# Will this change to a Trainium2 kernel pass its check?

The kernel runs 3 model parts in a row (lintf, moonenc, read2) on the 8 cores of one Trainium2 chip. It is written with Tile and Bass and kept as a source tree under src/, which a build step joins into one file. The check builds it, runs it in the instruction-level simulator with the race detector on, and compares the outputs with a reference. The source before the change passes.

## The change

~~~diff
--- a/src/lintf/program.py
+++ b/src/lintf/program.py
@@ -1,6 +1,7 @@
 from src.common import banks, exchange, warm
 from src.common.names import AF
-from src.lintf import merge, mix, mlp, norm1, project
+from src.lintf import late, merge, mix, mlp, norm1, project
+from src.lintf.config import LATE_WINDOWS
 from src.moonenc import program as moonenc
 from src.moonenc.project import tables
 from src.read2 import fill
@@ -95,7 +96,8 @@
     K.act.preload_act_table(AF.Exp)
     mlp.bias(K)
     mlp.total(K, 0)
-    fill.window(K, WINDOWS["part"])
+    K.pe.wait_ge(K.lm.pa, 2)
+    late.window(K, LATE_WINDOWS[0])
     for p in (1, 2, 3):
         mlp.total(K, p)
 
--- a/src/moonenc/program.py
+++ b/src/moonenc/program.py
@@ -20,7 +20,6 @@
     K.pool.sem_inc(T.vec, 1)
     for e in (K.pe, K.act, K.dve):
         e.wait_ge(T.vec, 6)
-    fill.wait_all(K, K.pe, WINDOWS["part"].stop)
     for l in range(2):
         if l == 0:
             x, moved = lintf_mlp.result(K)
@@ -29,8 +28,7 @@
             normed.centered(K, mlp.result(K), T.dvA, T.poA, C.DV_A)
         project.scaled(K, l)
         if l == 0:
-            late.window(K, LC.LATE_WINDOWS[0])
-            spin(4, 2)
+            spin(4, 5)
         else:
             fill.turns(K, WINDOWS["norm1"])
             spin(2, 1)
--- a/src/order.py
+++ b/src/order.py
@@ -6,10 +6,10 @@
 OWN = ("l.xo", "m.cos", "m.sin")
 REST = (
     ("lm", "land_mix", 16), ("lm", "out_mix", 16), "r.tab0",
-    ("lm", "land_h3", 16), ("lm", "out_h", 64), "r.tab1", "m.wq0", "m.wk0", "m.wv0",
-    ("lm", "land_p3", 16), ("lm", "out_p", 64), "m.wo0", "m.up00", "m.up01", "m.b_up0",
-    ("mm", "land_qkv0", 16), ("mm", "out_qkv0", 32), "m.dn00", "m.dn01", "m.wq1", "m.wk1", "m.wv1",
-    ("mm", "land_mix0", 16), ("mm", "out_mix0", 16), "r.tab2", "r.tab3",
+    ("lm", "land_h3", 16), ("lm", "out_h", 64), "m.wq0", "m.wk0", "m.wv0", "m.up00", "m.up01", "m.b_up0",
+    ("lm", "land_p3", 16), ("lm", "out_p", 64), "m.wo0", "r.tab1",
+    ("mm", "land_qkv0", 16), ("mm", "out_qkv0", 32), "m.dn00", "m.dn01", "r.tab2",
+    ("mm", "land_mix0", 16), ("mm", "out_mix0", 16), "m.wq1", "m.wk1", "m.wv1", "r.tab3",
     ("mm", "peC", 4), "m.wo1", ("mm", "peC", 9), "m.up10", "m.up11", "m.b_up1",
     ("mm", "land_qkv1", 16), ("mm", "out_qkv1", 32), "m.dn10", "m.dn11", "r.g_m", "r.g_out", "r.tab4",
     ("mm", "land_mix1", 16), ("mm", "out_mix1", 16), "r.gate", "r.up", "r.wd", "r.tab5",
--- a/src/read2/config.py
+++ b/src/read2/config.py
@@ -5,15 +5,14 @@
 SLOT = (2, 1, 3, 0, 4, 5)
 _WINDOWS = {
     "h": ((5, "dve"), (6, "dve"), (7, "dve"), (4, "act")),
-    "part": ((5, "act"), (6, "dve"), (3, "act")),
-    "mix0": ((2, "dve"),),
+    "mix0": ((2, "dve"), (3, "dve")),
     "norm1": ((5, "dve"), (6, "dve")),
     "qkv1": ((7, "act"), (0, "dve"), (1, "act")),
     "v1": ((4, "dve"),),
     "second1": ((7, "act"), (0, "dve")),
-    "h1": ((5, "act"), (7, "dve"), (6, "act"), (4, "dve"), (3, "act")),
+    "h1": ((5, "act"), (7, "dve"), (6, "act"), (4, "dve"), (3, "act"), (5, "dve")),
     "pt": ((6, "act"), (7, "dve"), (3, "act"), (2, "dve")),
-    "h2": ((6, "act"), (4, "dve"), (5, "act"), (7, "dve"), (3, "act")),
+    "h2": ((6, "act"), (4, "dve"), (5, "act"), (7, "dve"), (3, "act"), (6, "dve")),
 }
 _BLOCKS = [(g, b) for g in range(6) for b in range(4)]
 UNITS = _BLOCKS[:12] + [(0, 4), (1, 4), (2, 4)] + _BLOCKS[12:16] + [(3, 4)] + _BLOCKS[16:20] + [(4, 4)] + _BLOCKS[20:] + [(5, 4)]
~~~

## Review

The diff moves late.window(K, LATE_WINDOWS[0]) out of src/moonenc/program.py into src/lintf/program.py behind a wait on K.lm.pa, and drops fill.wait_all there. This look, from the moonenc hunk, asks what stands around those calls and which other waits and fills follow them.

~~~text
$ cat -n src/moonenc/program.py | sed -n '1,80p'
1	from src.common import banks, warm
2	from src.lintf import config as LC
3	from src.lintf import late
4	from src.lintf import mlp as lintf_mlp
5	from src.moonenc import attend, mlp, normed, project
6	from src.moonenc import config as C
7	from src.read2 import fill
8	from src.read2.config import WINDOWS
9	def prepare(K):
10	    K.pool.memset(K.m.hM[96:, 3, :], 1.0).then_inc(K.mm.vec, 1)
11	    for n, t in enumerate((K.m.qT, K.m.kT)):
12	        K.pool.wait_ge(K.mm.vec, 3 + n)
13	        K.pool.memset(t[:], 0.0).then_inc(K.mm.vec, 1)
14	def run(K):
15	    M, T = K.m, K.mm
16	    def spin(bank, count):
17	        warm.spin(K.pe, K.c.ident, banks.bank(K.pairs, bank), count)
18	    for n, sends in (("ready", 1), ("mix", 1), ("h", 4)):
19	        K.pool.wait_ge(getattr(K.lm, "out_" + n), 16 * sends)
20	    K.pool.sem_inc(T.vec, 1)
21	    for e in (K.pe, K.act, K.dve):
22	        e.wait_ge(T.vec, 6)
23	    fill.wait_all(K, K.pe, WINDOWS["part"].stop)
24	    for l in range(2):
25	        if l == 0:
26	            x, moved = lintf_mlp.result(K)
27	            normed.centered(K, [(x, (K.lm.sm, 1))], T.dvA, T.poA, 0, moved)
28	        else:
29	            normed.centered(K, mlp.result(K), T.dvA, T.poA, C.DV_A)
30	        project.scaled(K, l)
31	        if l == 0:
32	            late.window(K, LC.LATE_WINDOWS[0])
33	            spin(4, 2)
34	        else:
35	            fill.turns(K, WINDOWS["norm1"])
36	            spin(2, 1)
37	        ready = [(T.dvA, 3)] if l == 0 else [(T.dvA, C.DV_A + 4), (T.acA, C.AC_A + 1)]
38	        normed.turned(K, M.hT, C.GAIN + 2 * l, 0, T.peA, T.acA, l * C.PE_A, *ready)
39	        if l:
40	            mlp.kept(K)
41	        spin(2 if l else 4, 2)
42	        project.sums(K, l)
43	        project.turn_by_position(K, l)
44	        if l == 0:
45	            late.window(K, LC.LATE_WINDOWS[1])
46	            late.send(K, 0)
47	            late.wait_all(K, K.pe, LC.LATE_WINDOWS[1].stop)
48	        else:
49	            fill.free(K)
50	            fill.out(K, WINDOWS["norm1"], "dve")
51	            K.pe.wait_ge(T.acC, C.AC_C)
52	            fill.window(K, WINDOWS["qkv1"])
53	            K.pe.wait_ge(T.acA, project.base_ac(l) + C.AC_A)
54	            fill.window(K, WINDOWS["v1"])
55	            fill.wait_all(K, K.pe, WINDOWS["v1"].stop)
56	        attend.run(K, l)
57	        if l == 0:
58	            late.window(K, LC.LATE_WINDOWS[2])
59	            fill.window(K, WINDOWS["mix0"])
60	            mlp.merge(K, l, lambda: (late.window(K, LC.LATE_WINDOWS[3]), spin(0, 5), fill.wait_all(K, K.pe, WINDOWS["mix0"].stop)))
61	            late.send(K, 1)
62	            late.wait_all(K, K.pe, 12)
63	        else:
64	            late.total(K, 1)
65	            mlp.merge(K, l, lambda: (fill.turns(K, WINDOWS["second1"]), spin(5, 3)))
66	            fill.out(K, WINDOWS["second1"], "act")
67	            fill.out(K, WINDOWS["second1"], "dve")
68	        mlp.hidden(K, l)
69	        fill.wait_all(K, K.pe, WINDOWS["second1" if l else "mix0"].stop)
70	        mlp.second(K, l)
~~~

Lines 45-69 show a fill.wait_all at line 60 in the lambda handed to mlp.merge, and that late.window for windows 1-3 still runs in moonenc. The mix0 window now includes bank 3. This look, from the name late in the diff, asks what late.window touches: banks, waits, readers and evacuating engines.

~~~text
$ cat -n src/lintf/late.py | sed -n '1,80p'
1	from src.common import banks, exchange, gaps, mm
2	from src.common.names import AF, OP, P
3	from src.lintf import config as C
4	def columns(n):
5	    return slice(C.NEXT + C.LATE_N * n, C.NEXT + C.LATE_N * (n + 1))
6	def window(K, units):
7	    pe, act, dve, L, M = K.pe, K.act, K.dve, K.l, K.lm
8	    for u in units:
9	        i, at = u // 2, columns(u % 2)
10	        for w in gaps.before(C.LATE, u):
11	            by = C.LATE[w][1]
12	            pe.wait_ge(M.bd if by == "dve" else M.ba, gaps.count(C.LATE, w + 1, by))
13	        acc = banks.bank(K.pairs, C.LATE[u][0])[:, : C.LATE_N]
14	        mm.chain(pe, acc, [(L.hid[:, m, i * P : (i + 1) * P], L.wd[:, m, at]) for m in range(4)]).then_inc(M.bp, 1)
15	        if C.LATE[u][1] == "dve":
16	            dve.wait_ge(M.bp, u + 1)
17	            dve.tensor_copy(L.part[:, i, at], acc).then_inc(M.bd, 1)
18	        else:
19	            act.wait_ge(M.bp, u + 1)
20	            act.activation(L.part[:, i, at], acc, AF.Copy).then_inc(M.ba, 1)
21	def send(K, half):
22	    pool, L, M = K.pool, K.l, K.lm
23	    pool.wait_ge(K.mm.land_qkv0, 16)
24	    pool.wait_ge(M.bd, gaps.count(C.LATE, 6 * half + 6, "dve"))
25	    pool.wait_ge(M.ba, gaps.count(C.LATE, 6 * half + 6, "act"))
26	    tiles, at = slice(3 * half, 3 * half + 3), slice(C.NEXT, C.D)
27	    mark = M.land_b1 if half else M.land_b0
28	    exchange.scatter(pool, L.got[:, tiles, at], L.part[:, tiles, at], mark, M.out_b, "R (S r) i c -> S (R r) i c", r=16)
29	def total(K, pair):
30	    pe, dve, L, M, c = K.pe, K.dve, K.l, K.lm, K.c
31	    pe.wait_ge(M.land_b0, 16)
32	    pe.wait_ge(M.land_b1, 16)
33	    row = slice(C.ROW_D, C.ROW_D + 1)
34	    for n in range(2):
35	        at = columns(n)
36	        pairs = [(c.ones[row, :96], c.rows[row, at])] + [(c.pick[:, 80 - 16 * i : 176 - 16 * i], L.got[:, i, at]) for i in range(6)]
37	        acc = banks.bank(K.pairs, 2 * pair + n)[:96, : C.LATE_N]
38	        mm.chain(pe, acc, pairs).then_inc(M.bs, 1)
39	        dve.wait_ge(M.bs, n + 1)
40	        dve.tensor_tensor(L.y[:, at], acc, L.x2[:, at], OP.add).then_inc(M.y, 1)
41	def wait_all(K, engine, units):
42	    engine.wait_ge(K.lm.bd, gaps.count(C.LATE, units, "dve"))
43	    engine.wait_ge(K.lm.ba, gaps.count(C.LATE, units, "act"))
~~~

The diff names fill.window, fill.wait_all and fill.turns from src/read2, and src/moonenc/program.py also calls fill.out. This look asks how fill places units on banks, what guards each bank and how the semaphores count.

~~~text
$ cat -n src/read2/fill.py | sed -n '1,80p'
1	from src.common import banks, gaps, mm
2	from src.common.names import AF, P
3	from src.common.stream import RING
4	from src.read2 import config as C
5	from src.order import N
6	def wait_all(K, engine, units):
7	    engine.wait_ge(K.rm.fd, gaps.count(C.FILL, units, "dve"))
8	    engine.wait_ge(K.rm.fa, gaps.count(C.FILL, units, "act"))
9	def free(K):
10	    K.pool.wait_ge(K.lm.out_b, 16 * 2)
11	    K.pool.sem_inc(K.mm.vec, 1)
12	    for e in (K.act, K.dve):
13	        e.wait_ge(K.mm.vec, 7)
14	def turns(K, units):
15	    pe, R = K.pe, K.r
16	    for u in units:
17	        g, b = C.UNITS[u]
18	        for w in gaps.before(C.FILL, u):
19	            by = C.FILL[w][1]
20	            pe.wait_ge(K.rm.fd if by == "dve" else K.rm.fa, gaps.count(C.FILL, w + 1, by))
21	        load = N[f"r.tab{g}"]
22	        pe.wait_ge(K.ring[load % RING], 16 * (load // RING + 1))
23	        out = banks.half(K.pairs, C.FILL[u][0])
24	        if b < 4:
25	            pairs = [(out[:, t * P : (t + 1) * P], R.tab[:, g * C.TILES + t, b * P : (b + 1) * P]) for t in range(C.TILES)]
26	        else:
27	            pairs = [(out[64 * (t // 4) : 64 * (t // 4) + 64, (t % 4) * P : (t % 4 + 1) * P], R.tab[:, g * C.TILES + t, 512:]) for t in range(C.TILES)]
28	        mm.turn(pe, K.c.ident, pairs).then_inc(K.rm.fp, 1)
29	def out(K, units, engine):
30	    R = K.r
31	    for u in units:
32	        if C.FILL[u][1] != engine:
33	            continue
34	        g, b = C.UNITS[u]
35	        src = banks.half(K.pairs, C.FILL[u][0])
36	        dst, src = (R.tabT[:, C.SLOT[g], b, :], src) if b < 4 else (R.tab4[:, g, :], src[:, :512])
37	        if engine == "dve":
38	            K.dve.wait_ge(K.rm.fp, u + 1)
39	            K.dve.tensor_copy(dst, src).then_inc(K.rm.fd, 1)
40	        else:
41	            K.act.wait_ge(K.rm.fp, u + 1)
42	            K.act.activation(dst, src, AF.Copy).then_inc(K.rm.fa, 1)
43	def window(K, units):
44	    turns(K, units)
45	    out(K, units, "act")
46	    out(K, units, "dve")
~~~

The lintf hunk puts K.pe.wait_ge(K.lm.pa, 2) and late.window between mlp.total(K, 0) and the totals 1 to 3. This look asks what stands ahead of that place on the engines in src/lintf/program.py.

~~~text
$ cat -n src/lintf/program.py | sed -n '45,115p'
45	    for s in "kq":
46	        project.elu_dve(K, 1, s)
47	    mix.scores(K, 1)
48	    mix.turned_k(K, 1)
49	    mix.outputs(K, 0)
50	    for h in range(2):
51	        mix.masked(K, 1, h)
52	    mix.states(K, 1)
53	    mix.divided(K, 0)
54	    spin(7, 1)
55	    mix.outputs(K, 1)
56	    mix.divided(K, 1)
57	    mix.turned(K, 0)
58	    merge.residual(K)
59	    spin(5, 2)
60	    mix.turned(K, 1)
61	    mix.send(K)
62	def run(K):
63	    def spin(bank, count):
64	        warm.spin(K.pe, K.c.ident, banks.bank(K.pairs, bank), count)
65	    start(K)
66	    spin(4, 15)
67	    heads(K, spin)
68	    merge.columns(K)
69	    spin(3, 8)
70	    merge.sums(K)
71	    spin(2, 10)
72	    merge.normed(K)
73	    merge.turned(K)
74	    merge.spread(K)
75	    merge.in_two(K)
76	    tables(K)
77	    moonenc.prepare(K)
78	    K.act.preload_act_table(AF.Gelu_apprx_tanh)
79	    spin(4, 2)
80	    fill.window(K, WINDOWS["h"])
81	    fill.wait_all(K, K.pe, WINDOWS["h"].stop)
82	    mlp.up(K, 0)
83	    mlp.up(K, 1)
84	    for i in (0, 1):
85	        mlp.down(K, i)
86	    mlp.send(K, 0)
87	    mlp.up(K, 2)
88	    mlp.up(K, 3)
89	    for i in (2, 3):
90	        mlp.down(K, i)
91	    mlp.send(K, 1)
92	    for i in (4, 5):
93	        mlp.down(K, i)
94	        mlp.send(K, i - 2)
95	    K.act.preload_act_table(AF.Exp)
96	    mlp.bias(K)
97	    mlp.total(K, 0)
98	    fill.window(K, WINDOWS["part"])
99	    for p in (1, 2, 3):
100	        mlp.total(K, p)
~~~

src/read2/fill.py lines 14-28 showed that fill.turns guards a bank through gaps.before and waits on ring loads, and lines 6-8 that fill.wait_all makes an engine wait on the fill counts; late.window at lines 6-20 of src/lintf/late.py reads L.hid and L.wd and writes L.part, after the change for window 0 ahead of the mm.vec gate of src/moonenc/program.py lines 18-22. This look, from names in the order.py hunk, asks how src/order.py numbers loads and what each entry waits on.

~~~text
$ cat -n src/order.py | sed -n '1,60p'
1	EARLY = ("l.g_a", "l.b_a", "l.g_m", "l.b_m", "l.b_mup", "m.g_a0", "m.g_m0", "m.g_a1", "m.g_m1")
2	FIRST = (
3	    "l.x0", "l.x1", "l.x2", "l.x3", "l.b_k", "l.b_q", "l.wk", "l.wq", "l.x4", "l.b_v", "l.wv", "l.x5",
4	    "l.b_o", "l.wo0", "l.wo1", "l.wu0", "l.wu1", "l.wd", "l.b_mdown", "m.b_dn",
5	)
6	OWN = ("l.xo", "m.cos", "m.sin")
7	REST = (
8	    ("lm", "land_mix", 16), ("lm", "out_mix", 16), "r.tab0",
9	    ("lm", "land_h3", 16), ("lm", "out_h", 64), "r.tab1", "m.wq0", "m.wk0", "m.wv0",
10	    ("lm", "land_p3", 16), ("lm", "out_p", 64), "m.wo0", "m.up00", "m.up01", "m.b_up0",
11	    ("mm", "land_qkv0", 16), ("mm", "out_qkv0", 32), "m.dn00", "m.dn01", "m.wq1", "m.wk1", "m.wv1",
12	    ("mm", "land_mix0", 16), ("mm", "out_mix0", 16), "r.tab2", "r.tab3",
13	    ("mm", "peC", 4), "m.wo1", ("mm", "peC", 9), "m.up10", "m.up11", "m.b_up1",
14	    ("mm", "land_qkv1", 16), ("mm", "out_qkv1", 32), "m.dn10", "m.dn11", "r.g_m", "r.g_out", "r.tab4",
15	    ("mm", "land_mix1", 16), ("mm", "out_mix1", 16), "r.gate", "r.up", "r.wd", "r.tab5",
16	)
17	N = {name: n for n, name in enumerate(EARLY + FIRST + OWN + tuple(x for x in REST if isinstance(x, str)))}
~~~

src/order.py lines 7-16 show REST as loads between semaphore gates; the change puts m.up00, m.up01 and m.b_up0 after lm.out_h but before lm.land_p3, and shifts m.wq1 after mm.out_mix0. This grep asks where those weights, L.part, L.hid, R.tab and the lm semaphores are placed, and which banks the tables LATE, FILL or DOWN name.

~~~text
$ grep -rnE '"?(part|got|hid|tab|tabT|tab4|wd|up0|up|hM|wq1?)"?[,:=] ?\(?.*[0-9]{3,}|LATE(_WINDOWS)? ?=|FILL ?=|RING ?=|\b(TOTAL|DOWN|SUMS?)\w* ?= ?|_WINDOWS ?=|\.pa\b|def (place|alloc|at)\b' src
src/common/arena.py:9:      ("wo", 16384), ("mlp", 16384), ("qkv", 8192), ("x", 12288), ("norm", 12288), ("hid", 6144), ("keep", 28256)])
src/common/banks.py:2:def place(nc):
src/common/stream.py:1:RING = 16
src/read2/config.py:6:_WINDOWS = {
src/read2/config.py:20:FILL = sum(_WINDOWS.values(), ())
src/read2/plan.py:19:        self.tabT = Zone(nc, "mlp", "r", span=span).put("tabT", [P, GROUPS, 4, 1024], BF)
src/read2/plan.py:21:        self.tab4 = z.put("tab4", [P, GROUPS, 512], BF)
src/build.py:181:    def place(name):
src/lintf/config.py:7:LATE = ((5, "act"), (7, "act"), (6, "act"), (5, "act"), (7, "dve"), (6, "act"), (5, "dve"), (7, "dve"), (4, "act"), (5, "dve"), (7, "act"), (6, "act"))
src/lintf/config.py:8:LATE_WINDOWS = (range(0, 3), range(3, 7), range(7, 10), range(10, 12))
src/lintf/mlp.py:6:DOWN = (7, 0, 1)
src/lintf/mlp.py:38:        pe.wait_ge(M.pd if i % 2 else M.pa, (i - 3) // 2 + 1)
src/lintf/mlp.py:46:        act.activation(L.part[:, i, : C.NEXT], acc, AF.Copy).then_inc(M.pa, 1)
src/lintf/mlp.py:51:    pool.wait_ge(M.pa, (i + n) // 2)
src/lintf/project.py:8:SUMS = ({"k": 4, "q": 5, "v": 6}, {"k": 10, "q": 11, "v": 12})
src/lintf/merge.py:21:    vectors.turn(pe, c, up, C.VEC_UP, 1, 512, 4)
src/lintf/plan.py:17:        self.wd = z.put("wd", [P, 4, 1024], BF)
src/lintf/plan.py:20:        self.got = zone("norm").put("got", [P, 6, 1024], BF)
src/lintf/plan.py:21:        self.hid = zone("hid").put("hid", [P, 4, 768], BF)
src/lintf/plan.py:22:        self.part = zone("wo").put("part", [P, 6, 1024], BF)
~~~

The grep placed L.part in zone wo, L.hid in zone hid and L.wd at src/lintf/plan.py lines 17-22, gave LATE banks 5, 7, 6 for window 0, and showed M.pa raised at src/lintf/mlp.py line 46; placement of the moonenc weights stayed unshown. This look asks which banks DOWN and mlp.total use, and what holds bank reuse.

~~~text
$ cat -n src/lintf/mlp.py | sed -n '1,80p'
1	from src.common import banks, exchange, mm
2	from src.common.names import AF, OP, P
3	from src.common.stream import RING
4	from src.lintf import config as C
5	from src.order import N
6	DOWN = (7, 0, 1)
7	def up(K, p):
8	    pe, act, L, M, c = K.pe, K.act, K.l, K.lm, K.c.cols
9	    i, n = C.PIECES[p]
10	    if p == 0:
11	        for load in (N["l.wu0"], N["l.wu1"]):
12	            pe.wait_ge(K.ring[load % RING], 16 * (load // RING + 1))
13	    pe.wait_ge(getattr(M, f"land_h{p}"), 16)
14	    rows = L.h2A[:, 1024 * i : 1024 * (i + n)].rearrange("p (s i j r) -> p j i s r", s=8, i=n, j=8)
15	    for g in (2 * p, 2 * p + 1):
16	        if g >= 3:
17	            pe.wait_ge(M.hid, 2 * (g - 3) + 2)
18	        acc = banks.bank(K.pairs, 4 + g % 3)
19	        for k in range(2):
20	            m = 2 * (g % 2) + k
21	            out = acc[:, k * n * P : (k + 1) * n * P].rearrange("p (i s r) -> p i s r", i=n, r=16)
22	            last = mm.chain(pe, out, [(L.wu[:, j, :].rearrange("p (c m) -> p m c", m=4)[:, m, :], rows[:, j]) for j in range(8)])
23	        last.then_inc(M.up, 1)
24	        act.wait_ge(K.vec, 5)
25	        act.wait_ge(M.up, g + 1)
26	        for k in range(2):
27	            m = 2 * (g % 2) + k
28	            src = acc[:, k * n * P : (k + 1) * n * P]
29	            act.activation(L.hid[:, m, i * P : (i + n) * P], src, AF.Gelu_apprx_tanh, bias=c[:, C.B_UP + m : C.B_UP + m + 1]).then_inc(M.hid, 1)
30	def down(K, i):
31	    pe, act, dve, L, M = K.pe, K.act, K.dve, K.l, K.lm
32	    if i == 0:
33	        pe.wait_ge(K.ring[N["l.wd"] % RING], 16 * (N["l.wd"] // RING + 1))
34	    pe.wait_ge(M.hid, 4 * sum(first <= i for first, _ in C.PIECES))
35	    if i in (1, 2):
36	        pe.wait_ge(M.ac3, 4 + i)
37	    if i >= 3:
38	        pe.wait_ge(M.pd if i % 2 else M.pa, (i - 3) // 2 + 1)
39	    acc = banks.bank(K.pairs, DOWN[i % 3])[:, : C.NEXT]
40	    mm.chain(pe, acc, [(L.hid[:, m, i * P : (i + 1) * P], L.wd[:, m, : C.NEXT]) for m in range(4)]).then_inc(M.dn, 1)
41	    if i % 2 == 0:
42	        dve.wait_ge(M.dn, i + 1)
43	        dve.tensor_copy(L.part[:, i, : C.NEXT], acc).then_inc(M.pd, 1)
44	    else:
45	        act.wait_ge(M.dn, i + 1)
46	        act.activation(L.part[:, i, : C.NEXT], acc, AF.Copy).then_inc(M.pa, 1)
47	def send(K, p):
48	    pool, L, M = K.pool, K.l, K.lm
49	    i, n = C.SENDS[p]
50	    pool.wait_ge(M.pd, (i + n + 1) // 2)
51	    pool.wait_ge(M.pa, (i + n) // 2)
52	    dst, src = L.got[:, i : i + n, : C.NEXT], L.part[:, i : i + n, : C.NEXT]
53	    exchange.scatter(pool, dst, src, getattr(M, f"land_p{p}"), M.out_p, "R (S r) i c -> S (R r) i c", r=16)
54	def bias(K):
55	    pe, M, c = K.pe, K.lm, K.c
56	    pe.wait_ge(K.ring[N["l.b_mdown"] % RING], 16 * (N["l.b_mdown"] // RING + 1))
57	    pe.wait_ge(M.dv3, 10)
58	    pe.wait_ge(M.ac3, 4)
59	    row = slice(C.ROW_D, C.ROW_D + 1)
60	    pe.wait_ge(M.two, 2)
61	    pairs = [(c.ones[row, :96], c.rows[row, : C.NEXT])] + [(c.ident[:96, :96], x[:]) for x in K.l.x2s]
62	    mm.chain(pe, banks.bank(K.pairs, 2)[:96, : C.NEXT], pairs, stop=False)
63	def total(K, p):
64	    pe, L, M = K.pe, K.l, K.lm
65	    i0, n = C.SENDS[p]
66	    pe.wait_ge(getattr(M, f"land_p{p}"), 16)
67	    last = p == len(C.SENDS) - 1
68	    pairs = [(K.c.pick[:, 80 - 16 * i : 176 - 16 * i], L.got[:, i, : C.NEXT]) for i in range(i0, i0 + n)]
69	    m = mm.chain(pe, banks.bank(K.pairs, 2)[:96, : C.NEXT], pairs, start=False, stop=last)
70	    if last:
71	        m.then_inc(M.sm, 1)
72	def result(K):
73	    act, L, M = K.act, K.l, K.lm
74	    acc = banks.bank(K.pairs, 2)[:96, : C.NEXT]
75	    def moved(semaphore, count):
76	        act.wait_ge(semaphore, count)
77	        act.activation(L.y[:, : C.NEXT], acc, AF.Copy).then_inc(M.y, 1)
78	    return acc, moved
~~~

DOWN at line 6 gives i = 3 bank 7, moved by act with M.pa, so pa 2 covers bank 7 for late unit 1; total uses bank 2. Open: early m.up00 and L.part bytes, late window 0 banks 5 to 7 against normed and scaled, bank 3 in mix0, ring numbers. From the plan.py paths, this grep asks which tensors share which zones.

~~~text
$ grep -rnE 'put\("?(tab|wo|up|dn|wq|wk|wv|w|b_|hid|h2|x2|y|hM|kT|qT|k|m)|[zZ]one\(|wo0|up[l0]|up\{|dn\{' src
src/common/consts.py:6:        z = Zone(nc, "const", "c")
src/common/consts.py:9:        self.mask = z.put("mask", [P, P], BF)
src/order.py:4:    "l.b_o", "l.wo0", "l.wo1", "l.wu0", "l.wu1", "l.wd", "l.b_mdown", "m.b_dn",
src/order.py:10:    ("lm", "land_p3", 16), ("lm", "out_p", 64), "m.wo0", "m.up00", "m.up01", "m.b_up0",
src/order.py:17:N = {name: n for n, name in enumerate(EARLY + FIRST + OWN + tuple(x for x in REST if isinstance(x, str)))}
src/moonenc/mlp.py:60:    for name in (f"up{l}0", f"up{l}1", f"b_up{l}"):
src/moonenc/mlp.py:90:        wait_load(K, f"dn{l}{n}")
src/moonenc/plan.py:6:        z = Zone(nc, "turnw", "m")
src/moonenc/plan.py:7:        self.w = {n: z.put("w" + n, [KP, KB, D], BF) for n in "qkvo"}
src/moonenc/plan.py:8:        self.up = z.put("up", [KP + 1, KB, HID], BF)
src/moonenc/plan.py:9:        self.dn = z.put("dn", [P, HB, D], BF)
src/moonenc/plan.py:10:        z = Zone(nc, "wo", "m")
src/moonenc/plan.py:12:        self.mixA = z.put("mixA", [OWN, 8, 52], BF)
src/moonenc/plan.py:14:        z = Zone(nc, "keep", "m", span=21696)
src/moonenc/plan.py:19:        self.hM = z.put("hM", [KP + 1, KB, OWN], BF)
src/moonenc/plan.py:21:        self.qT = z.put("qT", [P, 768], BF)
src/moonenc/plan.py:22:        self.kT = z.put("kT", [P, 768], BF)
src/moonenc/plan.py:30:        self.mix = z.put("mix", [P, 6, 52], BF)
src/moonenc/plan.py:31:        self.mT = z.put("mT", [KP, KB, OWN], BF)
src/moonenc/plan.py:32:        self.hid = z.put("hid", [P, HB, OWN], BF)
src/moonenc/plan.py:33:        self.y = z.put("y", [OWN, D], BF)
src/moonenc/plan.py:36:        self.mv = z.put("mv", [OWN, 2], F32)
src/moonenc/loads.py:21:            out[f"m.up{l}{n}"] = M.up[: C.KP, :, cols], up[:, :, cols]
src/moonenc/loads.py:22:            out[f"m.dn{l}{n}"] = M.dn[:, rows, :], dn[:, rows, :]
src/moonenc/loads.py:23:        out[f"m.b_up{l}"] = M.up[C.KP : C.KP + 1, 3, :], ins["b_up"][l : l + 1, :]
src/read2/plan.py:7:        z = Zone(nc, "read", "r")
src/read2/plan.py:9:        self.wd = z.put("wd", [KP, 2, D], BF)
src/read2/plan.py:13:        self.h2A = z.put("h2A", [P, D], BF)
src/read2/plan.py:17:        self.tab = Zone(nc, "table", "r").put("tab", [P, GROUPS * TILES, D], BF)
src/read2/plan.py:19:        self.tabT = Zone(nc, "mlp", "r", span=span).put("tabT", [P, GROUPS, 4, 1024], BF)
src/read2/plan.py:20:        z = Zone(nc, "wo", "r")
src/read2/plan.py:21:        self.tab4 = z.put("tab4", [P, GROUPS, 512], BF)
src/read2/plan.py:25:        z = Zone(nc, "turnw", "r")
src/read2/plan.py:29:        self.hid = z.put("hid", [P, HID], BF)
src/read2/plan.py:30:        self.hidT = z.put("hidT", [KP, 2, P], BF)
src/read2/plan.py:32:        self.h2 = z.put("h2", [OWN, D], BF)
src/read2/plan.py:33:        self.h2T = z.put("h2T", [P, 5, P], BF)
src/read2/plan.py:39:        self.mv = z.put("mv", [OWN, 2], F32)
src/read2/plan.py:40:        self.ms = z.put("ms", [OWN, 1], F32)
src/read2/plan.py:51:        self.wide = z.put("wide", [OWN, 8, OWN], BF)
(70 lines in all)
~~~

m.up lies in zone turnw after the four weights of src/moonenc/plan.py line 7, and R.tab in zone table; the output was cut before src/lintf. This grep, from zones turnw, table, wo and hid, asks where those zones lie in src/common/arena.py and which lintf tensors share them, to weigh early m.up00, r.tab2 and L.part.

~~~text
$ grep -rnE '"turnw"|"table"|[^Z]zone\("|^ +\("|(L|self)\.(wu|wd|h2A|hA|got|wo|x2|x2s|y|x) = |Zone\(nc, "(wo|norm|hid)"|def before|return .*(max|for w)|def count' src
src/common/arena.py:8:_lay([("const", 6656), ("turnw", 37440), ("table", 55296), ("read", 13120),
src/common/arena.py:9:      ("wo", 16384), ("mlp", 16384), ("qkv", 8192), ("x", 12288), ("norm", 12288), ("hid", 6144), ("keep", 28256)])
src/common/softmax.py:3:    return dve.tensor_reduce(out, scores, AX.XY, OP.max, negate=True)
src/common/gaps.py:1:def count(table, units, engine):
src/common/gaps.py:3:def before(table, u):
src/common/gaps.py:4:    return [w for w in range(u) if table[w][0] == table[u][0]][-1:]
src/order.py:8:    ("lm", "land_mix", 16), ("lm", "out_mix", 16), "r.tab0",
src/order.py:9:    ("lm", "land_h3", 16), ("lm", "out_h", 64), "r.tab1", "m.wq0", "m.wk0", "m.wv0",
src/order.py:10:    ("lm", "land_p3", 16), ("lm", "out_p", 64), "m.wo0", "m.up00", "m.up01", "m.b_up0",
src/order.py:11:    ("mm", "land_qkv0", 16), ("mm", "out_qkv0", 32), "m.dn00", "m.dn01", "m.wq1", "m.wk1", "m.wv1",
src/order.py:12:    ("mm", "land_mix0", 16), ("mm", "out_mix0", 16), "r.tab2", "r.tab3",
src/order.py:13:    ("mm", "peC", 4), "m.wo1", ("mm", "peC", 9), "m.up10", "m.up11", "m.b_up1",
src/order.py:14:    ("mm", "land_qkv1", 16), ("mm", "out_qkv1", 32), "m.dn10", "m.dn11", "r.g_m", "r.g_out", "r.tab4",
src/order.py:15:    ("mm", "land_mix1", 16), ("mm", "out_mix1", 16), "r.gate", "r.up", "r.wd", "r.tab5",
src/moonenc/plan.py:6:        z = Zone(nc, "turnw", "m")
src/moonenc/plan.py:10:        z = Zone(nc, "wo", "m")
src/moonenc/plan.py:16:        self.x = z.put("x", [OWN, D], F32)
src/moonenc/plan.py:33:        self.y = z.put("y", [OWN, D], BF)
src/read2/plan.py:9:        self.wd = z.put("wd", [KP, 2, D], BF)
src/read2/plan.py:13:        self.h2A = z.put("h2A", [P, D], BF)
src/read2/plan.py:17:        self.tab = Zone(nc, "table", "r").put("tab", [P, GROUPS * TILES, D], BF)
src/read2/plan.py:20:        z = Zone(nc, "wo", "r")
src/read2/plan.py:24:        self.y = y[:OWN]
src/read2/plan.py:25:        z = Zone(nc, "turnw", "r")
src/read2/loads.py:5:    table = ins["table"].rearrange("(v p) c -> p v c", p=P)
src/lintf/plan.py:8:        self.x = zone("x").put("x", [P, 6, 1024], BF)
src/lintf/plan.py:9:        self.xh = zone("hid").put("xh", [P, 3, 1024], BF)
src/lintf/plan.py:10:        z = zone("read")
src/lintf/plan.py:11:        self.x2s = [z.put("x2" + n, [96, NEXT], BF) for n in ("hi", "lo")]
src/lintf/plan.py:12:        self.hT = zone("norm").put("hT", [P, 8, 768], BF)
src/lintf/plan.py:13:        z = zone("qkv")
src/lintf/plan.py:15:        self.wo = zone("wo").put("wo", [P, 8, 1024], BF)
src/lintf/plan.py:16:        z = zone("mlp")
src/lintf/plan.py:17:        self.wd = z.put("wd", [P, 4, 1024], BF)
src/lintf/plan.py:18:        self.wu = z.put("wu", [P, 8, 512], BF)
src/lintf/plan.py:19:        self.h2A = zone("x").put("h2A", [P, 6144], BF)
src/lintf/plan.py:20:        self.got = zone("norm").put("got", [P, 6, 1024], BF)
src/lintf/plan.py:21:        self.hid = zone("hid").put("hid", [P, 4, 768], BF)
src/lintf/plan.py:22:        self.part = zone("wo").put("part", [P, 6, 1024], BF)
src/lintf/plan.py:23:        z = zone("keep")
(42 lines in all)
~~~

Arena zones turnw and table show no lintf line among the 40 of 42 printed, R.tab shares none shown, L.wd lies at mlp bytes 0 to 8191. gaps.before gives the last earlier unit on the same bank in the same table. From moonenc/program.py lines 26-60, this grep asks which banks normed, scaled, attend and merge use around late window 0 and mix0.

~~~text
$ grep -rnE 'banks\.|BANK|PAIR|, [0-9]\)\[|^def (centered|scaled|turned|sums|run|merge|kept|hidden|second|result)|^[A-Z_]+ = \(' src/moonenc
src/moonenc/config.py:5:UP = (5, 5, 3)
src/moonenc/config.py:6:ON_ACT = (1, 4)
src/moonenc/mlp.py:22:    return [(slice(n * C.HALF, (n + 1) * C.HALF), banks.bank(K.pairs, k)[: C.OWN, : C.HALF]) for n, k in enumerate(pair)]
src/moonenc/mlp.py:23:def merge(K, l, meanwhile):
src/moonenc/mlp.py:34:        out = banks.half(K.pairs, 6 * n)
src/moonenc/mlp.py:37:        src, dst = banks.half(K.pairs, 6 * n)[: C.KP, : 2 * C.OWN], M.mT[:, 2 * n : 2 * n + 2, :].rearrange("p b t -> p (b t)")
src/moonenc/mlp.py:58:def hidden(K, l):
src/moonenc/mlp.py:62:    warm.spin(pe, K.c.ident, banks.bank(K.pairs, 6), 2)
src/moonenc/mlp.py:65:        acc = banks.bank(K.pairs, 4 + g)
src/moonenc/mlp.py:80:def second(K, l):
src/moonenc/mlp.py:103:def result(K):
src/moonenc/mlp.py:105:def kept(K):
src/moonenc/project.py:15:def scaled(K, l):
src/moonenc/project.py:21:def sums(K, l):
src/moonenc/project.py:26:        out = banks.bank(K.pairs, 2 + n)[: C.OWN, : C.D]
src/moonenc/project.py:43:    v = banks.bank(K.pairs, 4)[: C.OWN, : C.D].rearrange("p (h e) -> p h e", e=C.E)
src/moonenc/plan.py:42:NAMES = ("peA", "acA", "dvA", "poA", "peB", "acB", "dvB", "sc", "mx", "ex", "tn", "evd", "eva", "va", "peC", "acC", "dvC", "poC", "vec")
src/moonenc/normed.py:16:def centered(K, parts, dv, po, dv0, moved=None):
src/moonenc/normed.py:41:def turned(K, out, gain, pair, pe, ac, pe0, *ready):
src/moonenc/normed.py:47:        bank = banks.half(K.pairs, 2 * pair + n)
src/moonenc/normed.py:51:        bank = banks.half(K.pairs, 2 * pair + n)
src/moonenc/normed.py:61:ORDER = (0, 2, 1, 3)
src/moonenc/attend.py:8:    k0, k1, q0, q1 = (banks.half(K.pairs, n)[:52] for n in (4, 5, 7, 6))
src/moonenc/attend.py:15:        dve.wait_ge(T.peB, pe0 + (1, 3, 4)[n])
src/moonenc/attend.py:41:def turned(K, l, i):
src/moonenc/attend.py:48:    out = banks.half(K.pairs, 4 + i % 2)
src/moonenc/attend.py:52:    T, src, dst = K.mm, banks.half(K.pairs, 4 + i % 2)[:, :768], K.m.pT[:, i % 2].rearrange("p t q -> p (t q)")
src/moonenc/attend.py:68:    out = banks.bank(K.pairs, 6)[:, i * 52 : (i + 1) * 52]
src/moonenc/attend.py:76:    out = banks.bank(K.pairs, 6)[:, :312].rearrange("p (i e) -> p i e", e=52)
src/moonenc/attend.py:80:def run(K, l):
src/moonenc/attend.py:82:        warm.spin(K.pe, K.c.ident, banks.bank(K.pairs, 7), count)
src/moonenc/program.py:14:def run(K):
src/moonenc/program.py:17:        warm.spin(K.pe, K.c.ident, banks.bank(K.pairs, bank), count)
~~~

The grep gave banks 0 and 1 to normed.turned at pair 0, banks 2 and up to project.sums, 4 to 7 to attend, so none printed puts 5 to 7 before window 1. src/moonenc/mlp.py line 22 takes its banks from pair, while lines 34 and 37 use 6 * n. This look asks which pair merge uses, and whether its PE writes wait for mix0 bank 3.

~~~text
$ cat -n src/moonenc/mlp.py | sed -n '1,79p'
1	from src.common import banks, mm, norm, warm
2	from src.common.names import AF, OP, P
3	from src.common.stream import RING
4	from src.moonenc import config as C
5	from src.moonenc import normed
6	from src.order import N
7	def wait_load(K, name):
8	    n = N["m." + name]
9	    K.pe.wait_ge(K.ring[n % RING], 16 * (n // RING + 1))
10	def in_two(K, n, *ready):
11	    pool, M, T = K.pool, K.m, K.mm
12	    hi, lo = M.xs[2 * n : 2 * n + 2]
13	    for semaphore, count in ready:
14	        pool.wait_ge(semaphore, count)
15	    pool.tensor_copy(hi[:], M.x[:]).then_inc(T.poC, 1)
16	    pool.wait_ge(T.poC, 2 + 2 * n)
17	    pool.tensor_tensor(lo[:], M.x[:], hi[:], OP.subtract).then_inc(T.poC, 1)
18	def opened(K, n):
19	    K.pe.wait_ge(K.mm.poC, 3 + 2 * n)
20	    return [(K.c.ident[: C.OWN, : C.OWN], x) for x in K.m.xs[2 * n : 2 * n + 2]]
21	def halves(K, pair):
22	    return [(slice(n * C.HALF, (n + 1) * C.HALF), banks.bank(K.pairs, k)[: C.OWN, : C.HALF]) for n, k in enumerate(pair)]
23	def merge(K, l, meanwhile):
24	    pe, act, dve, M, T = K.pe, K.act, K.dve, K.m, K.mm
25	    pe0, ac0, dv0 = l * C.PE_C, l * C.AC_C, l * C.DV_C
26	    sums = halves(K, C.PROJ)
27	    pe.wait_ge(K.lm.y, 3 if l else 1)
28	    opening = opened(K, 1) if l else [(K.c.ident[: C.OWN, : C.OWN], M.x0)]
29	    for at, acc in sums:
30	        mm.chain(pe, acc, [(one, x[:, at]) for one, x in opening], stop=False)
31	    pe.wait_ge(T.land_mix[l], 16)
32	    x = M.mixA[:].rearrange("p s e -> p (s e)").rearrange("p (c b) -> p b c", b=4)
33	    for n in range(2):
34	        out = banks.half(K.pairs, 6 * n)
35	        mm.turn(pe, K.c.ident, [(out[: C.KP, b * C.OWN : (b + 1) * C.OWN], x[:, 2 * n + b, :]) for b in range(2)]).then_inc(T.peC, 1)
36	    for n, engine in enumerate((dve, act)):
37	        src, dst = banks.half(K.pairs, 6 * n)[: C.KP, : 2 * C.OWN], M.mT[:, 2 * n : 2 * n + 2, :].rearrange("p b t -> p (b t)")
38	        engine.wait_ge(T.peC, pe0 + n + 1)
39	        if n == 0:
40	            dve.tensor_copy(dst, src).then_inc(T.dvC, 1)
41	        else:
42	            act.activation(dst, src, AF.Copy).then_inc(T.acC, 1)
43	    wait_load(K, f"wo{l}")
44	    pe.wait_ge(T.dvC, dv0 + 1)
45	    pe.wait_ge(T.acC, ac0 + 1)
46	    for n, (at, acc) in enumerate(sums):
47	        mm.chain(pe, acc, [(M.mT[:, b, :], M.w["o"][:, b, at]) for b in range(C.KB)], start=False).then_inc(T.peC, 1)
48	        dve.wait_ge(T.peC, pe0 + 3 + n)
49	        norm.moments(dve, M.st[:, n : n + 1], acc, C.HALF).then_inc(T.dvC, 1)
50	        act.wait_ge(T.dvC, dv0 + 2 + n)
51	        moved = act.activation(M.x[:, at], acc, AF.Copy)
52	    moved.then_inc(T.acC, 1)
53	    meanwhile()
54	    normed.rows(K, M.x[:], T.dvC, T.poC, l * C.PO_C, dv0 + 2, (T.acC, ac0 + 2))
55	    if l == 0:
56	        in_two(K, 0, (T.acC, ac0 + 2))
57	    normed.turned(K, M.hM, C.GAIN + 2 * l + 1, 1, T.peC, T.acC, pe0 + 4, (T.dvC, dv0 + 6))
58	def hidden(K, l):
59	    pe, act, M, T = K.pe, K.act, K.m, K.mm
60	    for name in (f"up{l}0", f"up{l}1", f"b_up{l}"):
61	        wait_load(K, name)
62	    warm.spin(pe, K.c.ident, banks.bank(K.pairs, 6), 2)
63	    m = 0
64	    for g, count in enumerate(C.UP):
65	        acc = banks.bank(K.pairs, 4 + g)
66	        for n in range(count):
67	            for b in normed.ORDER:
68	                if m + n == 0:
69	                    normed.wait_block(K, b, (T.dvC, l * C.DV_C + 6), (T.acC, l * C.AC_C + 2))
70	                k = C.KP + (b == C.KB - 1)
71	                w = M.up[:k, b, :].rearrange("p (c m) -> p m c", m=C.HB)[:, m + n, :]
72	                out = acc[:, n * C.OWN : (n + 1) * C.OWN]
73	                last = pe.matmul(out, w, M.hM[:k, b, :], start=b == 0, stop=b == 3, skip_group_check=True)
74	        last.then_inc(T.peC, 1)
75	        act.wait_ge(T.peC, l * C.PE_C + 7 + g)
76	        dst = M.hid[:, m : m + count, :].rearrange("p m t -> p (m t)")
77	        act.activation(dst, acc[:, : count * C.OWN], AF.Gelu_apprx_tanh).then_inc(T.acC, 1)
78	        m += count
79	    act.preload_act_table(AF.Exp)
~~~

merge takes its pair from C.PROJ at line 26, opens those banks at line 30 before meanwhile at line 53, and for l = 0 PE waits in merge ahead of that opening on lm.y alone, on no fill count. This look, from that name, asks whether PROJ in src/moonenc/config.py contains bank 3.

~~~text
$ cat -n src/moonenc/config.py | sed -n '1,45p'
1	D, HEADS, E, TILES, OWN, EPS = 416, 8, 52, 6, 96, 1e-5
2	KB, KP, HB = 4, 104, 13
3	HID = 1664
4	SCALE = 0.138675049
5	UP = (5, 5, 3)
6	ON_ACT = (1, 4)
7	GAIN, VEC = 32, 32
8	ROW = 64
9	PE_A, AC_A, DV_A, PO_A = 5, 5, 13, 3
10	PE_B, AC_B, DV_B = 4, 1, 5
11	PE_C, AC_C, DV_C, PO_C = 11, 8, 8, 5
12	HALF = 208
13	PROJ, SECOND = (1, 3), ((7, 4), (0, 1))
~~~

src/moonenc/config.py line 13 gives PROJ = (1, 3), so it contains bank 3, which the change adds to mix0. Whether out for h1 and h2 stands behind a blocked instruction, and the ring stream's own ordering, were not shown.

## Verdict

1. The change drops fill window part, adds (3, "dve") to mix0, runs late window 0 earlier and reorders loads.
2. Late window 0 uses banks 5, 7, 6. pa 2 is the copy of down 3 from bank 7 (lintf/mlp.py 38-46), and down waits for M.hid. normed.turned at pair 0 uses banks 0 and 1; project.sums uses 2 + n. Likely closed.
3. m.up lies in turnw, R.tab in table. No printed lintf line names either zone, but two matches were cut; likely closed.
4. Bank 3 before: part's copy was awaited by PE at moonenc/program.py 23. mix0 held bank 2, which PROJ does not use.
5. Bank 3 now: program.py 59 turns the second mix0 unit into bank 3, and DVE copies it out after fp (fill.py 38-39). Next on PE, mlp.merge opens C.PROJ = (1, 3) at mlp.py 29-30. Ahead of that stands a wait on lm.y for 1 (line 27), an increment from lintf/mlp.py 77 that says nothing of the fill copy. The wait on fd comes in meanwhile at line 53, after the opening and the projection. The matmul into bank 3 is thus unordered with DVE's read: a data race. This weighs most.
6. Open: h1 and h2 reuse banks 5 and 6 within a window, which could block if turns and out are split; ring ordering was not read. Both weigh less.

Forecast: data race.

## The check

~~~text
tile_stack_lintf_moonenc_read2.py: 41 modules, 1891 lines
E   concourse.bass_interp.WorkerRaceCondition: Worker process crashed during simulation: 1 (exit code 1), 2 (exit code 1), 3 (exit code 1), 4 (exit code 1), 5 (exit code 1), 6 (exit code 1), 7 (exit code 1), 8 (exit code 1)
E   Worker 1 raised bass_rust.PsumBankConflict: PSUM bank conflict (core 0): DVE READ(pair1) and the earlier PE WRITE(pair1) both use PSUM bank 3, partitions 0-31, and nothing orders them: the earlier instruction is PE instruction #670 and engine DVE is only synchronized with PE instructions through #668. Two engines may not access one 2048-byte PSUM bank within the same 32-partition quadrant at the same time, reads included and whether or not their bytes overlap (here partitions 0-95 on PE and 0-127 on DVE): the bank is one single-ported RAM per partition and the hardware does not arbitrate. On trn2 the NEFF runs to completion and NRT reports TRAINIUM_NC_ERROR_TYPE_PSUM_COLLISION (NRT_EXEC_COMPLETED_WITH_ERR, code 1004), a colliding read can return corrupted data and a colliding Activation or DVE write is mostly dropped; measured for every pairing of a PE write, an Activation read or write and a DVE read or write in one block, clean across quadrants and across banks. Order the two with a semaphore wait, or put them on different banks. (neuron-cc's scheduler fences such pairs, in a p
E   Prior Instruction I-1650 :  PE Matmult out=[dt.float32@pair1_set+512:[[1024, 96], [1, 208]]] in=[dt.bfloat16@timed_kernel/l_y_134_set+208:[[1024, 96], [1, 208]], dt.bfloat16@timed_kernel/c_ident_94_set:[[128, 96], [1, 96]]] start_tensor_calc=True stop_tensor_calc=False tile_size=(128, 128) tile_position=(0, 0)  layer=timed_kernel
E   Current Instruction I-1647 : DVE TensorCopy wait:S[r_fp]>=6 out=[dt.bfloat16@timed_kernel/r_tabT_184_set+5120:[[24576, 128], [1, 1024]]] in=[dt.bfloat16@pair1_set+1024:[[2048, 128], [1, 1024]]]  update:S[r_fd]++1 layer=timed_kernel
E   Prior WRITE AP: PhysicalAccessPattern(ap=[[1024, 96], [1, 208]], offset=512, dtype=dt.float32, dynamic_ap_info=None, memref='pair1', memsetref='pair1_set', shape_register=None, bass_ap=None)
E   Current READ AP: PhysicalAccessPattern(ap=[[2048, 128], [1, 1024]], offset=1024, dtype=dt.bfloat16, dynamic_ap_info=None, memref='pair1', memsetref='pair1_set', shape_register=None, bass_ap=None)
E   Prior Instruction Traceback:
E     File "test_sim_stack_lintf_moonenc_read2.py", line 1161, in test_tile_stack_lintf_moonenc_read2
E       _rtest()
E     File "test_sim_stack_lintf_moonenc_read2.py", line 867, in test_tile_stack_lintf_moonenc_read2
E       _ret = tile_stack_lintf_moonenc_read2_kernel(tc, ins, outs)
E     File "src/main.py:12, in tile_stack_lintf_moonenc_read2_kernel
E       schedule__run(tc, ins, outs)
E     File "src/schedule.py:64, in schedule__run
E       moonenc_program__run(K)
E     File "src/moonenc/program.py:58, in moonenc_program__run
E       moonenc_mlp__merge(K, l, lambda: (lintf_late__window(K, lintf_config__LATE_WINDOWS[3]), spin(0, 5), read2_fill__wait_all(K, K.pe, read2_config__WINDOWS["mix0"].stop)))
E     File "src/moonenc/mlp.py:30, in moonenc_mlp__merge
E       common_mm__chain(pe, acc, [(one, x[:, at]) for one, x in opening], stop=False)
E     File "src/common/mm.py:4, in common_mm__chain
E       last = pe.matmul(out, lhsT, rhs, start=start and n == 0, stop=stop and n == len(pairs) - 1, skip_group_check=True)
E   Current Instruction Traceback:
E     File "test_sim_stack_lintf_moonenc_read2.py", line 1161, in test_tile_stack_lintf_moonenc_read2
E       _rtest()
E     File "test_sim_stack_lintf_moonenc_read2.py", line 867, in test_tile_stack_lintf_moonenc_read2
E       _ret = tile_stack_lintf_moonenc_read2_kernel(tc, ins, outs)
E     File "src/main.py:12, in tile_stack_lintf_moonenc_read2_kernel
E       schedule__run(tc, ins, outs)
E     File "src/schedule.py:64, in schedule__run
E       moonenc_program__run(K)
E     File "src/moonenc/program.py:57, in moonenc_program__run
E       read2_fill__window(K, read2_config__WINDOWS["mix0"])
E     File "src/read2/fill.py:46, in read2_fill__window
E       read2_fill__out(K, units, "dve")
E     File "src/read2/fill.py:39, in read2_fill__out
E       K.dve.tensor_copy(dst, src).then_inc(K.rm.fd, 1)
E   (The other workers' errors are in this exception's `raised`, and on stderr.)
1 failed
~~~

## Finding the cause

The run shows the opening matmul of merge, src/moonenc/mlp.py line 30, writing bank 3 while the DVE copy of mix0's second unit, waiting on r_fp for 6, is not ordered with it. This grep, from WINDOWS in the same call, asks where each window is issued, above all h1 and h2, whose reuse of banks 5 and 6 stayed open.

~~~text
$ grep -rnE 'WINDOWS|fill\.(window|turns|out|wait_all|free)' src
src/schedule.py:66:        fill.wait_all(K, K.pool, len(FILL))
src/moonenc/program.py:8:from src.read2.config import WINDOWS
src/moonenc/program.py:33:            fill.turns(K, WINDOWS["norm1"])
src/moonenc/program.py:43:            late.window(K, LC.LATE_WINDOWS[1])
src/moonenc/program.py:45:            late.wait_all(K, K.pe, LC.LATE_WINDOWS[1].stop)
src/moonenc/program.py:47:            fill.free(K)
src/moonenc/program.py:48:            fill.out(K, WINDOWS["norm1"], "dve")
src/moonenc/program.py:50:            fill.window(K, WINDOWS["qkv1"])
src/moonenc/program.py:52:            fill.window(K, WINDOWS["v1"])
src/moonenc/program.py:53:            fill.wait_all(K, K.pe, WINDOWS["v1"].stop)
src/moonenc/program.py:56:            late.window(K, LC.LATE_WINDOWS[2])
src/moonenc/program.py:57:            fill.window(K, WINDOWS["mix0"])
src/moonenc/program.py:58:            mlp.merge(K, l, lambda: (late.window(K, LC.LATE_WINDOWS[3]), spin(0, 5), fill.wait_all(K, K.pe, WINDOWS["mix0"].stop)))
src/moonenc/program.py:63:            mlp.merge(K, l, lambda: (fill.turns(K, WINDOWS["second1"]), spin(5, 3)))
src/moonenc/program.py:64:            fill.out(K, WINDOWS["second1"], "act")
src/moonenc/program.py:65:            fill.out(K, WINDOWS["second1"], "dve")
src/moonenc/program.py:67:        fill.wait_all(K, K.pe, WINDOWS["second1" if l else "mix0"].stop)
src/read2/config.py:6:_WINDOWS = {
src/read2/config.py:19:FILL = sum(_WINDOWS.values(), ())
src/read2/config.py:20:WINDOWS = {}
src/read2/config.py:21:for _name, _units in _WINDOWS.items():
src/read2/config.py:22:    _at = max((w.stop for w in WINDOWS.values()), default=0)
src/read2/config.py:23:    WINDOWS[_name] = range(_at, _at + len(_units))
src/read2/program.py:3:from src.read2.config import WINDOWS
src/read2/program.py:6:    fill.window(K, WINDOWS["h1"])
src/read2/program.py:10:    fill.window(K, WINDOWS["pt"])
src/read2/program.py:13:    fill.window(K, WINDOWS["h2"])
src/lintf/config.py:8:LATE_WINDOWS = (range(0, 3), range(3, 7), range(7, 10), range(10, 12))
src/lintf/program.py:4:from src.lintf.config import LATE_WINDOWS
src/lintf/program.py:8:from src.read2.config import WINDOWS
src/lintf/program.py:81:    fill.window(K, WINDOWS["h"])
src/lintf/program.py:82:    fill.wait_all(K, K.pe, WINDOWS["h"].stop)
src/lintf/program.py:100:    late.window(K, LATE_WINDOWS[0])
~~~

h1, pt and h2 are issued whole through fill.window in src/read2/program.py lines 6, 10 and 13, so turns and out are not split there; fill.turns is split from fill.out for norm1 and second1. This look, from those lines, asks what follows each window in src/read2/program.py and whether it waits for the enlarged windows.

~~~text
$ cat -n src/read2/program.py | sed -n '1,60p'
1	from src.common import banks, warm
2	from src.read2 import combine, fill, mlp, readout
3	from src.read2.config import WINDOWS
4	def enter(K):
5	    mlp.enter(K)
6	    fill.window(K, WINDOWS["h1"])
7	    mlp.hidden(K)
8	    warm.spin(K.pe, K.c.ident, banks.bank(K.pairs, 3), 2)
9	    mlp.partial(K)
10	    fill.window(K, WINDOWS["pt"])
11	    mlp.residual(K)
12	    mlp.total(K)
13	    fill.window(K, WINDOWS["h2"])
14	def leave(K):
15	    readout.run(K)
16	    combine.mixer(K)
17	    combine.result(K)
~~~

src/read2/program.py lines 5-13 put mlp.hidden and mlp.partial after h1 and give no wait on fill between, so the added units of h1 and h2 on banks 5 and 6 need their followers checked. This grep, from those calls, asks which banks the read2 modules use and where they wait on the fill counts.

~~~text
$ grep -rnE 'banks\.|\.fd|\.fa|fill\.|^def ' src/read2
src/read2/readout.py:4:def rows(K):
src/read2/readout.py:7:    a, b = (banks.half(K.pairs, n) for n in (2, 3))
src/read2/readout.py:16:def scores(K, g):
src/read2/readout.py:30:def running_max(K, g):
src/read2/readout.py:41:def weights(K, g):
src/read2/readout.py:52:def turned(K, g):
src/read2/readout.py:57:    out = banks.half(K.pairs, 4 + g % 2)
src/read2/readout.py:63:def sums(K, g):
src/read2/readout.py:74:def values(K, g):
src/read2/readout.py:98:def run(K):
src/read2/readout.py:116:def send(K):
src/read2/mlp.py:6:def wait_load(K, engine, name):
src/read2/mlp.py:9:def inverse_rms(K, first, second, dv0):
src/read2/mlp.py:23:def enter(K):
src/read2/mlp.py:39:def hidden(K):
src/read2/mlp.py:43:    turned = [banks.half(K.pairs, n)[: C.KP, :384] for n in range(2)]
src/read2/mlp.py:54:    acc = banks.bank(K.pairs, 2)
src/read2/mlp.py:64:def partial(K):
src/read2/mlp.py:66:    out = banks.half(K.pairs, 3)[: C.KP, :256]
src/read2/mlp.py:76:        acc = banks.bank(K.pairs, 4 + n)[:, : C.HALF]
src/read2/mlp.py:88:def residual(K):
src/read2/mlp.py:94:def total(K):
src/read2/fill.py:6:def wait_all(K, engine, units):
src/read2/fill.py:7:    engine.wait_ge(K.rm.fd, gaps.count(C.FILL, units, "dve"))
src/read2/fill.py:8:    engine.wait_ge(K.rm.fa, gaps.count(C.FILL, units, "act"))
src/read2/fill.py:9:def free(K):
src/read2/fill.py:14:def turns(K, units):
src/read2/fill.py:20:            pe.wait_ge(K.rm.fd if by == "dve" else K.rm.fa, gaps.count(C.FILL, w + 1, by))
src/read2/fill.py:23:        out = banks.half(K.pairs, C.FILL[u][0])
src/read2/fill.py:29:def out(K, units, engine):
src/read2/fill.py:35:        src = banks.half(K.pairs, C.FILL[u][0])
src/read2/fill.py:39:            K.dve.tensor_copy(dst, src).then_inc(K.rm.fd, 1)
src/read2/fill.py:42:            K.act.activation(dst, src, AF.Copy).then_inc(K.rm.fa, 1)
src/read2/fill.py:43:def window(K, units):
src/read2/loads.py:3:def loads(R, ins):
src/read2/program.py:4:def enter(K):
src/read2/program.py:6:    fill.window(K, WINDOWS["h1"])
src/read2/program.py:8:    warm.spin(K.pe, K.c.ident, banks.bank(K.pairs, 3), 2)
src/read2/program.py:10:    fill.window(K, WINDOWS["pt"])
src/read2/program.py:13:    fill.window(K, WINDOWS["h2"])
(45 lines in all)
~~~

src/schedule.py line 66 was shown holding one fill.wait_all over len(FILL) on pool. This look, from that line, asks how schedule.py orders read2's enter and leave around it, and whether other engines are gated there.

~~~text
$ cat -n src/schedule.py | sed -n '40,90p'
40	    exchange.gather(K.pool, y1[:, :, :], K.m.y[:], K.rm.land_y1, K.rm.sent, "R p f -> S R p f")
41	    K.sp.wait_ge(K.rm.land_y0, 16)
42	    K.sp.wait_ge(K.rm.land_y1, 16)
43	    K.sp.sem_inc(K.gone, 1)
44	def placed(K):
45	    own = [getattr(K.r, n) for n in K.r.READOUT]
46	    found = []
47	    for plan in (K.c, K.l, K.m, K.r):
48	        for v in vars(plan).values():
49	            found += v if isinstance(v, list) else list(v.values()) if isinstance(v, dict) else [v]
50	    found = [t for t in found if hasattr(t, "alloc_name") and all(t is not o for o in own)]
51	    both = [K.c.ident, K.r.h2A, K.r.rmsA, K.r.tab, K.r.tabT, K.r.tab4, *K.pairs]
52	    results = [K.l.y, K.m.y]
53	    layers = [t[:] for t in found + K.pairs if all(t is not y for y in results)]
54	    return layers, [t[:] for t in results], [t[:] for t in own + both if t is not K.r.finA]
55	def run(tc, ins, outs):
56	    K = setup(tc, ins)
57	    nc = tc.nc
58	    y = [nc.dram_tensor(f"y{n}_all", [8, 96, width], BF) for n, width in ((0, 1024), (1, 416))]
59	    layers, results, readout_only = placed(K)
60	    with tc.tile_critical(name="layers", done={(K.end, 1): layers, (K.gone, 1): [t[:, :, :] for t in y] + results}):
61	        K.act.preload_act_table(AF.Exp)
62	        weights(K)
63	        lintf.run(K)
64	        moonenc.run(K)
65	        read2.enter(K)
66	        fill.wait_all(K, K.pool, len(FILL))
67	        K.pool.sem_inc(K.end, 1)
68	        spread_results(K, *y)
69	    for n in range(2):
70	        nc.sync.dma_start(outs[n].rearrange("(i s r) c -> s i r c", s=8, r=16), y[n][:, :, :].rearrange("s (i r) c -> s i r c", r=16))
71	    tc.no_sync_barrier()
72	    with tc.tile_critical(name="readout", done={(K.end2, 1): readout_only, (K.gone2, 1): [K.r.finA[:]]}):
73	        read2.leave(K)
74	        K.sp.wait_ge(K.rm.land_fin, 16)
75	        K.sp.sem_inc(K.gone2, 1)
76	        for n, sends in (("qkv0", 2), ("qkv1", 2), ("mix0", 1), ("mix1", 1)):
77	            K.pool.wait_ge(getattr(K.mm, "out_" + n), 16 * sends)
78	        K.pool.wait_ge(K.rm.sent, 16 * 12)
79	        K.pool.sem_inc(K.end2, 1)
80	    nc.sync.dma_start(outs[2][:, :], K.r.finA[:])
~~~

src/read2/mlp.py uses banks 0 to 5 on the printed lines, and schedule.py line 66 waits on pool for the whole of FILL; neither touches the fault. Bank 3 in mix0 is the named conflict, while gaps.before can order two units on bank 2. What remains is whether putting both units on bank 2 cures it.

The message names the DVE TensorCopy of src/read2/fill.py line 39, waiting on r_fp for 6 and reading bank 3, against the PE matmul of src/moonenc/mlp.py line 30 writing bank 3. The change made mix0 in src/read2/config.py ((2, "dve"), (3, "dve")). fill.window at src/moonenc/program.py line 57 turns unit 5 into bank 3; PE then enters merge, which opens C.PROJ = (1, 3) after only a wait on lm.y for 1. The wait on the fill counts stands in meanwhile, at src/moonenc/mlp.py line 53, after the opening. So PE can overwrite bank 3 before DVE has copied the turned table out of it. The (3, "dve") entry set it off; bank 2 is next turned after meanwhile.

~~~diff
--- a/src/read2/config.py
+++ b/src/read2/config.py
@@ -5,7 +5,7 @@
 SLOT = (2, 1, 3, 0, 4, 5)
 _WINDOWS = {
     "h": ((5, "dve"), (6, "dve"), (7, "dve"), (4, "act")),
-    "mix0": ((2, "dve"), (3, "dve")),
+    "mix0": ((2, "dve"), (2, "dve")),
     "norm1": ((5, "dve"), (6, "dve")),
     "qkv1": ((7, "act"), (0, "dve"), (1, "act")),
     "v1": ((4, "dve"),),
~~~

The bank 3 conflict should go away: gaps.before makes PE wait for the first DVE copy before the second turn into bank 2, and the wait in meanwhile covers bank 2 before normed.turned. The check likely passes, unless another hazard of the change lies later.

~~~text
tile_stack_lintf_moonenc_read2.py: 41 modules, 1891 lines
Relative error of output 0 in the simulator: 3.094e-03
Relative error of output 1 in the simulator: 3.559e-03
Relative error of output 2 in the simulator: 9.280e-03
1 passed
~~~

## Why

The change added (3, "dve") to mix0 in src/read2/config.py, so the window's second unit was turned into PSUM bank 3 and copied out by DVE. mlp.merge, issued next, opens C.PROJ = (1, 3) at src/moonenc/mlp.py line 30, while the PE wait on the fill counts stands in meanwhile, at line 53. The failing run named this pair: the DVE TensorCopy waiting on r_fp for 6 and the PE matmul from line 30, unordered on bank 3. With only that entry moved to bank 2, the check passed.

In these runs, mix0 failed with a unit on bank 3, which merge wrote before its wait on the fill counts, and held with both units on bank 2, which normed.turned wrote after that wait, as with the single bank 2 unit before the change.

Read before the verdict: src/moonenc/program.py:1-80, src/lintf/late.py:1-80, src/read2/fill.py:1-80, src/lintf/program.py:45-115, src/order.py:1-60, src/lintf/mlp.py:1-80, src/moonenc/mlp.py:1-79, src/moonenc/config.py:1-45.
